# Will this change to a Trainium2 kernel pass its check?

The kernel runs 3 model parts in a row (granite350, mixerl, yuan) on the 8 cores of one Trainium2 chip. It is written with Tile and Bass and kept as a source tree under src/, which a build step joins into one file. The check builds it, runs it in the instruction-level simulator with the race detector on, and compares the outputs with a reference. The source before the change passes.

## The change

~~~diff
--- a/src/granite350/attention.py
+++ b/src/granite350/attention.py
@@ -9,22 +9,22 @@
 def run(S, nc, k):
     m, c, ar = k.g, k.consts, k.arena
     k.attn = st = State()
-    for q, mark in enumerate(keys.turn(S, nc, k, 0, 4)):
-        st.ready[q] = [mark]
+    st.ready = dict(enumerate(keys.turn(S, nc, k, 0, 4)))
     warm.keep(S, nc, k, 6, 6)
     st.vx_ready = keys.values(S, nc, k)
     for t, zeros in zip(scores.ORDER, (0, 5, 3, 4)):
         scores.unit(S, nc, k, 0, t)
         warm.keep(S, nc, k, 6, zeros)
-    S.pe.wait(*st.ready[1][0])
+    for mark in st.ready[1]:
+        S.pe.wait(*mark)
     scores.rows(S, nc, k, 0)
     nothing = lambda: None
     for kv in range(4):
         u = [lambda t=t: scores.unit(S, nc, k, kv + 1, t) for t in scores.ORDER]
         rows = lambda: scores.rows(S, nc, k, kv + 1)
         between = [
-            [nothing, u[0], lambda: project(S, nc, k), u[1], lambda: (u[2](), u[3]()), rows],
-            [nothing, lambda: turn(S, nc, k), u[0], u[1], lambda: (u[2](), u[3]()), rows],
+            [nothing, u[0], u[1], lambda: (u[2](), u[3]()), lambda: project(S, nc, k), rows],
+            [nothing, nothing, lambda: turn(S, nc, k), u[0], u[1], lambda: (u[2](), u[3](), rows())],
             [nothing, u[0], u[1], u[2], u[3], rows],
             [nothing, lambda: flip(S, nc, k, 0), nothing, nothing, nothing, nothing],
         ][kv]
@@ -40,7 +40,7 @@
 def turn(S, nc, k):
     st = k.attn
     S.pe.wait(S.dve, st.max_done[7])
-    marks = keys.turn(S, nc, k, 1, 0)
+    marks = sum(keys.turn(S, nc, k, 1, 0), [])
     marks += [query.turn(S, nc, k, kv, kv, st.rotated) for kv in (2, 3)]
     st.ready[2] = st.ready[3] = marks
 def flip(S, nc, k, kp):
--- a/src/granite350/front.py
+++ b/src/granite350/front.py
@@ -15,7 +15,7 @@
     S.dve.mark(nc.vector.memset(m.kT[64:128], 0.0))
     S.pe.wait(S.pool, ident)
     S.pe.wait(S.dve, zeros)
-    warm.keep(S, nc, k, 5, 16)
+    warm.keep(S, nc, k, 5, 8)
     S.dve.settle(nc.vector.tensor_copy(c.cols[:, 0:16], c.gains[0][:]))
     ss = norms.square_sum(S, nc, m.junk0[:], m.x[:], k.ss1)
     S.pool.wait(S.act, ss)
@@ -34,6 +34,7 @@
     for h in range(2):
         S.pe.wait(S.dve, flipped[h])
         done = accumulate(S, nc, ar.bank(2)[:, 0:256], [(m.hT[:, i, :], w[:, i, :]) for i in range(4 * h, 4 * h + 4)], first=h == 0, last=h == 1)
+    warm.keep(S, nc, k, 5, 20)
     S.dve.wait(S.pe, done)
     S.dve.wait(S.pool, r1)
     a, b = m.rope_a[:, 0:256], m.rope_b[:, 0:256]
--- a/src/granite350/keys.py
+++ b/src/granite350/keys.py
@@ -5,15 +5,19 @@
     bank = k.arena.bank(bank).bitcast(BF)
     srcs = [m.kall[:, b, 128 * kp : 128 * kp + 128] for b in range(8)]
     t = transpose.blocks(S, nc, c.ident, [bank[:, 128 * b : 128 * b + 128] for b in range(8)], srcs)
-    marks = []
-    for q, (line, copy) in enumerate(((S.act, nc.scalar.copy), (S.dve, nc.vector.tensor_copy))):
-        line.wait(S.pe, t)
+    marks = [[], []]
+    for q in range(2):
         dst = m.kT[0:64, 2 * kp + q].rearrange("p b t -> p (b t)")
-        marks.append((line, line.mark(copy(dst, bank[64 * q : 64 * q + 64, :]))))
+        for h, (line, copy) in enumerate(((S.act, nc.scalar.copy), (S.dve, nc.vector.tensor_copy))):
+            half = slice(512 * h, 512 * h + 512)
+            line.wait(S.pe, t)
+            marks[q].append((line, line.mark(copy(dst[:, half], bank[64 * q : 64 * q + 64, half]))))
     return marks
 def values(S, nc, k):
-    m = k.g
-    done = S.pool.mark(nc.gpsimd.tensor_copy(m.vx[:, :, :, 0:64], m.vall[:].rearrange("p j (k e) -> p j k e", k=4)))
+    m, done = k.g, []
+    for kp in range(2):
+        src = m.vall[:, :, 128 * kp : 128 * kp + 128].rearrange("p j (k e) -> p j k e", k=2)
+        done += [S.pool.mark(nc.gpsimd.tensor_copy(m.vx[:, :, 2 * kp : 2 * kp + 2, 0:64], src))] * 2
     S.leave(S.pool, m.vx, m.vall)
     return done
 
--- a/src/granite350/order.py
+++ b/src/granite350/order.py
@@ -8,15 +8,15 @@
     own = [(nc.sync, tile, k.sems[n], [(tile[:], src[:].unsqueeze(0).broadcast_to((128, 128)))]) for n, (tile, src) in k.rows.items()]
     x, cos, sin = (front.own_rows(k, n, t) for n, t in (("x", g.x), ("cos", k.cos), ("sin", k.sin)))
     rows_to_all = dict(repeat="R (j i) f -> S (i R) j f", sizes={"i": 16})
-    k.stream.batch(gains[0], x, "w_k", cos, sin, "w_v")
+    k.stream.batch(gains[0], x, "w_k", cos, sin, "w_q0")
     with k.beats.section("granite_front") as S:
         front.run(S, nc, k)
     ex.send(g.kall[:], g.kr[:], **rows_to_all)
+    k.stream.batch("w_q1", sent=(g.kr,))
     with k.beats.section("granite_query") as S:
         query.run(S, nc, k)
     ex.send(g.vall[:], g.v[:], **rows_to_all)
-    k.stream.batch("w_q1", sent=(g.kr, g.v))
-    k.stream.batch("w_o1", gains[1], rows, *own, "y_in1", behind=(g.kall, g.vall))
+    k.stream.batch("w_o1", gains[1], rows, *own, "y_in1", behind=(g.kall, g.vall), sent=(g.v,))
     with k.beats.section("granite_own") as S:
         attention.run(S, nc, k)
         mixout.run(S, nc, k)
--- a/src/granite350/probs.py
+++ b/src/granite350/probs.py
@@ -36,7 +36,7 @@
     m, st = k.g, k.attn
     q = len(PACKS) * kv + i
     out = context(k, kv)
-    S.pe.wait(S.pool, st.vx_ready)
+    S.pe.wait(S.pool, st.vx_ready[kv])
     S.pe.wait(S.act, st.exp_done[q])
     for b, at, n in spans(PACKS[i]):
         for t in range(4 - n, 4):
--- a/src/granite350/query.py
+++ b/src/granite350/query.py
@@ -7,11 +7,11 @@
     S.pool.settle(nc.gpsimd.memset(m.kT[64:65], 1.0))
     S.leave(S.pool, m.kT)
     S.dve.wait(S.pe, project(S, nc, k, 0, 0))
+    warm.keep(S, nc, k, 5, 4)
     w_v = k.stream.tiles["w_v"]
     S.act.wait(S.pe, accumulate(S, nc, ar.bank(3)[:, 0:256], [(m.hT[:, i, :], w_v[:, i, :]) for i in range(8)]))
     S.act.mark(nc.scalar.activation(m.v[:], ar.bank(3)[:, 0:256], ACT.Copy, scale=k.r1))
     S.leave(S.act, m.v)
-    warm.keep(S, nc, k, 5, 6)
     S.dve.settle(products(nc, k, 0, 0))
     ready = (S.dve, S.dve.mark(combine(nc.vector, k, 0)))
     for kv in range(2):
~~~

## Review

The change splits key and value copies, names w_q0 instead of w_v in the first stream batch, places the w_q1 batch before the query section, and reorders attention work. This listing is to show which files exist under src and so where the helpers may lie.

~~~text
$ wc -l src/*
    1 src/NAME
  206 src/build.py
   41 src/common/arena.py
   59 src/common/consts.py
   41 src/common/exchange.py
    5 src/common/matmul.py
   20 src/common/norms.py
    7 src/common/reduce.py
   38 src/common/section.py
   35 src/common/stream.py
    4 src/common/transpose.py
    5 src/common/types.py
   11 src/common/warm.py
   58 src/granite350/attention.py
    7 src/granite350/config.py
   48 src/granite350/front.py
   18 src/granite350/keys.py
   52 src/granite350/mixout.py
  100 src/granite350/mlp.py
   36 src/granite350/order.py
   63 src/granite350/plan.py
   55 src/granite350/probs.py
   45 src/granite350/query.py
   13 src/granite350/rope.py
   29 src/granite350/scores.py
   11 src/main.py
   73 src/mixerl/channels.py
    5 src/mixerl/config.py
   17 src/mixerl/fold.py
   10 src/mixerl/hand.py
   43 src/mixerl/order.py
    7 src/mixerl/output.py
   39 src/mixerl/plan.py
   37 src/mixerl/tokens.py
   19 src/results.py
   12 src/schedule.py
   44 src/setup.py
    5 src/yuan/config.py
   13 src/yuan/fold.py
   71 src/yuan/hidden.py
   34 src/yuan/norm.py
   24 src/yuan/order.py
    8 src/yuan/output.py
   40 src/yuan/plan.py
 1509 total
~~~

The listing showed src/common/arena.py with 41 lines. The hazards are PSUM bank sharing and the kT and vx half copies. How does arena.py define the banks?

~~~text
$ cat -n src/common/arena.py | sed -n '1,41p'
1	from src.common.types import F32, U8
2	SLOT, SLOTS = 8192, 13
3	RING, CONST, RECV, WORK = 0, 106496, 110592, 163328
4	END = 212832
5	CELLS = dict(
6	    x=2048, y0=2048, hT=2048, rope_a=4096, rope_b=4096, kr=512, v=512, qr=2048, vx=4160, kT=8192, qT=4096, p=4096,
7	    mixT=2048, mixN=2048, small=512, small2=512, xs=2080, xo=2080, part=2048,
8	)
9	class Arena:
10	    def __init__(self, nc, stack):
11	        self.nc = nc
12	        self.base = -(-nc.sbuf_base // 32) * 32
13	        stack.enter_context(nc.sbuf_tensor("arena", [128, END], U8))
14	        at, self.cells = WORK, {}
15	        for name, size in CELLS.items():
16	            self.cells[name] = (at, at + size)
17	            at += size
18	        assert at <= END, at
19	        self.pairs = [nc.alloc_psum_tensor(f"pair{i}", [128, 1024], F32) for i in range(4)]
20	    def place(self, name, shape, dtype, offset):
21	        return self.nc.alloc_sbuf_tensor_at(name, list(shape), dtype, offset=self.base + offset)
22	    def cell(self, cell, name, shape, dtype, at=0, wide=False):
23	        a, b = self.cells[cell]
24	        size = 4 if dtype == F32 else 2
25	        for d in shape[1:]:
26	            size *= d
27	        assert wide or a + at + size <= b, (name, at, size)
28	        return self.place(name, shape, dtype, a + at)
29	    def bank(self, i):
30	        return self.pairs[i // 2][:, 512 * (i % 2) : 512 * (i % 2) + 512]
31	class Region:
32	    def __init__(self, arena, start, end):
33	        self.arena, self.at, self.end = arena, start, end
34	    def __call__(self, name, shape, dtype, size):
35	        n = size
36	        for d in shape[1:]:
37	            n *= d
38	        t = self.arena.place(name, shape, dtype, self.at)
39	        self.at += -(-n // 32) * 32
40	        assert self.at <= self.end, (name, self.at, self.end)
41	        return t
~~~

The diff moves calls inside attention.run, in the between lists. What does the whole original attention.py show of the between lists, of project and turn and of the marks that they wait on?

~~~text
$ cat -n src/granite350/attention.py | sed -n '1,58p'
1	from src.common import transpose, warm
2	from src.common.types import ACT, BF
3	from src.granite350 import keys, probs, query, scores
4	class State:
5	    def __init__(self):
6	        self.ready, self.vx_ready, self.packs = {}, 0, 0
7	        self.max_done, self.rows_done, self.exp_done, self.values_done = {}, {}, {}, {}
8	        self.normed, self.bank_free, self.mix_ready = {}, {}, {}
9	def run(S, nc, k):
10	    m, c, ar = k.g, k.consts, k.arena
11	    k.attn = st = State()
12	    for q, mark in enumerate(keys.turn(S, nc, k, 0, 4)):
13	        st.ready[q] = [mark]
14	    warm.keep(S, nc, k, 6, 6)
15	    st.vx_ready = keys.values(S, nc, k)
16	    for t, zeros in zip(scores.ORDER, (0, 5, 3, 4)):
17	        scores.unit(S, nc, k, 0, t)
18	        warm.keep(S, nc, k, 6, zeros)
19	    S.pe.wait(*st.ready[1][0])
20	    scores.rows(S, nc, k, 0)
21	    nothing = lambda: None
22	    for kv in range(4):
23	        u = [lambda t=t: scores.unit(S, nc, k, kv + 1, t) for t in scores.ORDER]
24	        rows = lambda: scores.rows(S, nc, k, kv + 1)
25	        between = [
26	            [nothing, u[0], lambda: project(S, nc, k), u[1], lambda: (u[2](), u[3]()), rows],
27	            [nothing, lambda: turn(S, nc, k), u[0], u[1], lambda: (u[2](), u[3]()), rows],
28	            [nothing, u[0], u[1], u[2], u[3], rows],
29	            [nothing, lambda: flip(S, nc, k, 0), nothing, nothing, nothing, nothing],
30	        ][kv]
31	        probs.head(S, nc, k, kv, between)
32	    nc.scalar.preload_act_table(ACT.Silu)
33	    S.leave(S.pe, m.hT, k.stream.tiles["w_q1"], m.kall, m.kT, m.qT, m.mrow, m.vx, m.qr, m.mixN, c.ident, c.mask, c.maskT, c.zeros, *m.p)
34	    S.leave(S.act, m.kT, m.qT, *m.p)
35	    S.leave(S.dve, m.kT, m.qT, m.mrow, m.mixN, m.mixT, m.small, m.rope_a, m.rope_b, k.cos, k.sin)
36	    S.leave(S.pool, m.qr, m.rope_a, m.rope_b)
37	def project(S, nc, k):
38	    st = k.attn
39	    st.bank_free[1], st.rotated = query.second(S, nc, k, 7)
40	def turn(S, nc, k):
41	    st = k.attn
42	    S.pe.wait(S.dve, st.max_done[7])
43	    marks = keys.turn(S, nc, k, 1, 0)
44	    marks += [query.turn(S, nc, k, kv, kv, st.rotated) for kv in (2, 3)]
45	    st.ready[2] = st.ready[3] = marks
46	def flip(S, nc, k, kp):
47	    m, c, st = k.g, k.consts, k.attn
48	    S.pe.wait(S.dve, st.max_done[15])
49	    S.pe.wait(S.dve, st.normed[2 * kp + 1])
50	    marks = []
51	    for half, (line, copy) in enumerate(((S.act, nc.scalar.copy), (S.dve, nc.vector.tensor_copy))):
52	        bank = k.arena.bank(2 * kp + half).bitcast(BF)
53	        srcs = [m.mixN[:, kp, t].rearrange("p a e -> p (a e)") for t in (2 * half, 2 * half + 1)]
54	        line.wait(S.pe, transpose.blocks(S, nc, c.ident, [bank[:, 0:128], bank[:, 128:256]], srcs))
55	        src = bank[:, 0:256].rearrange("p (j g i) -> p g j i", j=4, g=4)
56	        out = m.mixT[:, kp].rearrange("p g (j i) -> p g j i", j=8)[:, :, 4 * half : 4 * half + 4, :]
57	        marks.append((line, line.mark(copy(out, src))))
58	    st.mix_ready[kp] = marks
~~~

The diff changes the vx_ready wait in probs.py and the order of hooks called between packs. How does the original probs.py call the between hooks, and which banks and marks does it use?

~~~text
$ cat -n src/granite350/probs.py | sed -n '1,55p'
1	from src.common.types import ACT, ALU
2	from src.granite350 import config as C
3	PACKS = ((0,), (1,), (2, 6), (3, 7), (4, 5))
4	def spans(pack):
5	    at = 0
6	    for b in pack:
7	        yield b, at, 4 - b // 2
8	        at += 128 * (4 - b // 2)
9	def head(S, nc, k, kv, between):
10	    st = k.attn
11	    S.pe.wait(S.act, st.rows_done[kv])
12	    for i, pack in enumerate(PACKS):
13	        between[i]()
14	        _scores(S, nc, k, kv, pack)
15	        if i:
16	            _values(S, nc, k, kv, i - 1)
17	    between[-1]()
18	    _values(S, nc, k, kv, len(PACKS) - 1)
19	    _normalize(S, nc, k, kv)
20	def _scores(S, nc, k, kv, pack):
21	    m, c, st = k.g, k.consts, k.attn
22	    q = st.packs
23	    bank = k.arena.bank(4 + q % 2)
24	    S.pe.wait(S.act, st.exp_done.get(q - 2, 0))
25	    for b, at, n in spans(pack):
26	        rhs = m.qT[:, kv, 2 * (b // 2) :].rearrange("p j g i -> p (j g i)")
27	        nc.tensor.matmul(bank[:, at : at + 128 * n], lhsT=m.kT[:, kv, b, :], rhs=rhs, start=True, stop=False)
28	        last = nc.tensor.matmul(bank[:, at : at + 128], lhsT=c.ident[:], rhs=c.maskT[:, b % 2, :], start=False, stop=True)
29	    S.act.wait(S.pe, S.pe.mark(last))
30	    S.act.wait(S.pe, st.values_done.get(q - 4, 0))
31	    st.exp_done[q] = S.act.mark(nc.scalar.activation(m.p[q % 4][:], bank, ACT.Exp, scale=C.SCORE_SCALE))
32	    st.packs += 1
33	def context(k, kv):
34	    return k.arena.bank(6 + kv % 2)[:, 0:260].rearrange("p (t e) -> p t e", t=4)
35	def _values(S, nc, k, kv, i):
36	    m, st = k.g, k.attn
37	    q = len(PACKS) * kv + i
38	    out = context(k, kv)
39	    S.pe.wait(S.pool, st.vx_ready)
40	    S.pe.wait(S.act, st.exp_done[q])
41	    for b, at, n in spans(PACKS[i]):
42	        for t in range(4 - n, 4):
43	            a = at + 128 * (t - 4 + n)
44	            first, end = b + t == 0, i == len(PACKS) - 1 and (b, t) == (5, 3)
45	            last = nc.tensor.matmul(out[:, t, :], lhsT=m.p[q % 4][:, a : a + 128], rhs=m.vx[:, b, kv, :], start=first, stop=end)
46	    st.values_done[q] = S.pe.mark(last)
47	def _normalize(S, nc, k, kv):
48	    m, st = k.g, k.attn
49	    out = context(k, kv)
50	    S.dve.wait(S.pe, st.values_done[len(PACKS) * kv + len(PACKS) - 1])
51	    inv = m.small[:, 48 + 4 * (kv % 2) : 52 + 4 * (kv % 2)]
52	    S.dve.settle(nc.vector.reciprocal(inv, out[:, :, 64]))
53	    mul = nc.vector.tensor_tensor(m.mixN[:, kv // 2, :, kv % 2, :], out[:, :, 0:64], inv.unsqueeze(2).broadcast_to((128, 4, 64)), op=ALU.mult)
54	    st.normed[kv] = S.dve.mark(mul)
55	    st.bank_free[kv + 2] = (S.dve, st.normed[kv])
~~~

The diff moves warm.keep in query.run, and turn calls query.turn. Which banks and waits does the original query.py use?

~~~text
$ cat -n src/granite350/query.py | sed -n '1,45p'
1	from src.common import transpose, warm
2	from src.common.matmul import accumulate
3	from src.common.types import ACT, BF
4	from src.granite350 import rope
5	def run(S, nc, k):
6	    m, ar = k.g, k.arena
7	    S.pool.settle(nc.gpsimd.memset(m.kT[64:65], 1.0))
8	    S.leave(S.pool, m.kT)
9	    S.dve.wait(S.pe, project(S, nc, k, 0, 0))
10	    w_v = k.stream.tiles["w_v"]
11	    S.act.wait(S.pe, accumulate(S, nc, ar.bank(3)[:, 0:256], [(m.hT[:, i, :], w_v[:, i, :]) for i in range(8)]))
12	    S.act.mark(nc.scalar.activation(m.v[:], ar.bank(3)[:, 0:256], ACT.Copy, scale=k.r1))
13	    S.leave(S.act, m.v)
14	    warm.keep(S, nc, k, 5, 6)
15	    S.dve.settle(products(nc, k, 0, 0))
16	    ready = (S.dve, S.dve.mark(combine(nc.vector, k, 0)))
17	    for kv in range(2):
18	        turn(S, nc, k, kv, 6 + kv, ready)
19	    S.leave(S.pe, m.hT, m.qr, k.consts.ident, k.consts.zeros, *ar.pairs, k.stream.tiles["w_q0"], w_v)
20	    S.leave(S.dve, m.rope_a, m.rope_b, m.qr, m.qT, m.small, k.cos, k.sin, ar.pairs[0], ar.pairs[3])
21	    S.leave(S.act, m.qT, m.small, ar.pairs[1], ar.pairs[3])
22	def second(S, nc, k, bank):
23	    S.dve.wait(S.pe, project(S, nc, k, 1, bank))
24	    emptied = S.dve, S.dve.mark(products(nc, k, 1, bank))
25	    S.pool.wait(*emptied)
26	    return emptied, (S.pool, S.pool.mark(combine(nc.gpsimd, k, 1)))
27	def project(S, nc, k, n, bank):
28	    wq = k.stream.tiles[f"w_q{n}"]
29	    return accumulate(S, nc, k.arena.bank(bank), [(k.g.hT[:, i, :], wq[:, i, :]) for i in range(8)])
30	def products(nc, k, n, bank):
31	    half = slice(512 * n, 512 * n + 512)
32	    return rope.products(nc, k, k.arena.bank(bank), k.g.rope_a[:, half], k.g.rope_b[:, half])
33	def combine(eng, k, n):
34	    half = slice(512 * n, 512 * n + 512)
35	    return rope.combine(eng, k.g.qr[:, half], k.g.rope_a[:, half], k.g.rope_b[:, half])
36	def turn(S, nc, k, kv, bank, ready):
37	    m, c = k.g, k.consts
38	    line, copy = ((S.act, nc.scalar.copy), (S.dve, nc.vector.tensor_copy))[kv % 2]
39	    bank = k.arena.bank(bank).bitcast(BF)
40	    S.pe.wait(*ready)
41	    srcs = [m.qr[:, 256 * kv + 64 * g : 256 * kv + 64 * g + 64] for g in range(4)]
42	    t = transpose.blocks(S, nc, c.ident, [bank[0:64, 128 * g : 128 * g + 128] for g in range(4)], srcs)
43	    line.wait(S.pe, t)
44	    src = bank[0:64, 0:512].rearrange("p (g j i) -> p g j i", g=4, i=16)
45	    return line, line.mark(copy(m.qT[0:64, kv].rearrange("p j g i -> p g j i"), src))
~~~

The reordered hooks call scores.unit at new points. Which PSUM banks do units and rows write in scores.py, and which waits precede them?

~~~text
$ cat -n src/granite350/scores.py | sed -n '1,29p'
1	from src.common.types import ALU, AX
2	ORDER = (3, 2, 1, 0)
3	def unit(S, nc, k, kv, t):
4	    m, c, st = k.g, k.consts, k.attn
5	    u, turn = 4 * kv + t, 4 * kv + ORDER.index(t)
6	    pair, n = k.arena.pairs[turn % 2], 256 * (t + 1)
7	    S.pe.wait(S.dve, st.max_done.get(turn - 2, 0))
8	    for mark in st.ready[kv]:
9	        S.pe.wait(*mark)
10	    lhsT = m.qT[:, kv, 2 * t : 2 * t + 2].rearrange("p j g i -> p (j g i)")
11	    keys = m.kT[:, kv].rearrange("p b t -> p (b t)")
12	    for a in range(0, n, 512):
13	        b = min(a + 512, n)
14	        nc.tensor.matmul(pair[:, a:b], lhsT=lhsT, rhs=keys[:, a:b], start=True, stop=b < n)
15	    diag = pair[:, 256 * t : n]
16	    last = nc.tensor.matmul(diag, lhsT=c.ident[:], rhs=c.mask[:].rearrange("p b t -> p (b t)"), start=False, stop=True)
17	    S.dve.wait(S.pe, S.pe.mark(last))
18	    inst = nc.vector.tensor_reduce(m.mrow[:, u : u + 1], pair[:, 0:n], axis=AX.X, op=ALU.max, negate=True)
19	    st.max_done[turn] = S.dve.mark(inst)
20	def rows(S, nc, k, kv):
21	    m, c, st = k.g, k.consts, k.attn
22	    out = k.arena.bank(6 + kv % 2)[0:1, :]
23	    S.pe.wait(*st.bank_free.get(kv, (S.dve, 0)))
24	    S.pe.wait(S.dve, st.max_done[4 * kv + 3])
25	    for t in range(4):
26	        u = 4 * kv + t
27	        last = nc.tensor.matmul(out[:, 128 * t : 128 * t + 128], lhsT=m.mrow[:, u : u + 1], rhs=c.ident[:], start=True, stop=True)
28	    S.act.wait(S.pe, S.pe.mark(last))
29	    st.rows_done[kv] = S.act.mark(nc.scalar.copy(m.qT[64:65, kv].rearrange("p j g i -> p (j g i)"), out))
~~~

Every bank wait in scores and probs stays explicit. The diff replaces the two copies of keys.turn by four and the single copy of keys.values by two. What does the original keys.py show of the sources of these copies?

~~~text
$ cat -n src/granite350/keys.py | sed -n '1,18p'
1	from src.common import transpose
2	from src.common.types import BF
3	def turn(S, nc, k, kp, bank):
4	    m, c = k.g, k.consts
5	    bank = k.arena.bank(bank).bitcast(BF)
6	    srcs = [m.kall[:, b, 128 * kp : 128 * kp + 128] for b in range(8)]
7	    t = transpose.blocks(S, nc, c.ident, [bank[:, 128 * b : 128 * b + 128] for b in range(8)], srcs)
8	    marks = []
9	    for q, (line, copy) in enumerate(((S.act, nc.scalar.copy), (S.dve, nc.vector.tensor_copy))):
10	        line.wait(S.pe, t)
11	        dst = m.kT[0:64, 2 * kp + q].rearrange("p b t -> p (b t)")
12	        marks.append((line, line.mark(copy(dst, bank[64 * q : 64 * q + 64, :]))))
13	    return marks
14	def values(S, nc, k):
15	    m = k.g
16	    done = S.pool.mark(nc.gpsimd.tensor_copy(m.vx[:, :, :, 0:64], m.vall[:].rearrange("p j (k e) -> p j k e", k=4)))
17	    S.leave(S.pool, m.vx, m.vall)
18	    return done
~~~

In attention, PE may now read vx for kv 0 while Pool still writes kv 2 and 3. Which pages speak of the race detector?

~~~text
$ grep -rnE 'race detector|detect_race|race_detect|bounding' docs
(library or docs, not printed)
~~~

The search pointed to docs/trainium-docs/memories/02-psum.md line 206: unordered accesses of two engines to one bank and quadrant conflict. keys.turn now has ACT and DVE read both halves of the same partitions of one bank; is a pair of reads exempt?

~~~text
$ cat -n docs/trainium-docs/memories/02-psum.md | sed -n '176,225p'
(library or docs, not printed)
~~~

The page answers that reads are not exempt: the ACT and DVE pair is named, disjoint columns included, and the detector guards bank and quadrant. Where does the library describe PsumBankConflict?

~~~text
$ grep -rnE 'PsumBankConflict|psum_bank_conflict|bank_conflict' lib/concourse
(library or docs, not printed)
~~~

The grep pointed to lib/concourse/race_detector.pyi line 44, where PsumBankConflict is a kind of RaceCondition, and to race_detector.py line 12. Do the stub lines around it say which pairs of accesses are reported and whether reads count?

~~~text
$ cat -n lib/concourse/race_detector.pyi | sed -n '1,80p'
(library or docs, not printed)
~~~

The stub answers the question: the detector reports two engines in one PSUM bank and one 32-partition quadrant without an order, reads included and bytes irrelevant. In the changed keys.turn, ACT and DVE read partitions 0 to 63 and then 64 to 127 of bank 4 after the same PE mark, with no wait between them. Does the check report this as a race?

## Verdict

1. The change splits the key copies by column, splits the vx copy and reorders hooks in attention.run.
2. Before, keys.py lines 9-12 gave ACT partitions 0-63 and DVE partitions 64-127 of the bank: different quadrants, so no order was needed.
3. Now each q gives ACT columns 0-511 and DVE columns 512-1023 of the same 64 partitions. arena.bank is 512 F32 columns, thus 1024 BF columns, one bank. In keys.turn both engines wait for PE mark t and not for each other. race_detector.pyi lines 44-49 report unordered engines in one bank and quadrant, reads included, bytes irrelevant. This weighs most and should fire at bank 4 for kp 0, likely first.
4. Bank reuse holds: scores.unit waits all ready[kv] marks and run waits both ready[1] marks before bank 4 is reused; turn waits max_done[7] for banks 0, 2 and 3; scores.rows waits bank_free[1] for bank 7.
5. vx halves have their own Pool marks, which probs._values waits for; the bytes are disjoint, although detector granularity for strides was not read.

Forecast: data race.

## The check

~~~text
tile_stack_granite350_mixerl_yuan.py: 42 modules, 1351 lines
E   concourse.bass_interp.WorkerRaceCondition: Worker process crashed during simulation: 1 (exit code 1), 2 (exit code 1), 3 (exit code 1), 4 (exit code 1), 5 (exit code 1), 6 (exit code 1), 8 (exit code 1)
E   Worker 1 raised bass_rust.PsumBankConflict: PSUM bank conflict (core 0): Activation READ(pair2) and the earlier DVE READ(pair2) both use PSUM bank 4, partitions 0-31, and nothing orders them: the earlier instruction is DVE instruction #18 and engine Activation is only synchronized with DVE instructions through #17. Two engines may not access one 2048-byte PSUM bank within the same 32-partition quadrant at the same time, reads included and whether or not their bytes overlap (here partitions 0-63 on DVE and 0-63 on Activation): the bank is one single-ported RAM per partition and the hardware does not arbitrate. On trn2 the NEFF runs to completion and NRT reports TRAINIUM_NC_ERROR_TYPE_PSUM_COLLISION (NRT_EXEC_COMPLETED_WITH_ERR, code 1004), a colliding read can return corrupted data and a colliding Activation or DVE write is mostly dropped; measured for every pairing of a PE write, an Activation read or write and a DVE read or write in one block, clean across quadrants and across banks. Order the two with a semaphore wait, or put them on different banks. (neuron-cc's scheduler fenc
E   Prior Instruction I-464 : DVE TensorCopy wait:S[DMAHOSTGEN1_88]>=16 out=[dt.bfloat16@timed_kernel/g_kT_107_set+512:[[4096, 64], [1, 512]]] in=[dt.bfloat16@pair2_set+512:[[2048, 64], [1, 512]]]  update:S[dve1]++1 layer=timed_kernel
E   Current Instruction I-462 : ACT TensorCopy wait:S[DMAHOSTGEN1_88]>=16 out=[dt.bfloat16@timed_kernel/g_kT_107_set:[[4096, 64], [1, 512]]] in=[dt.bfloat16@pair2_set:[[2048, 64], [1, 512]]]  update:S[act1]++1 layer=timed_kernel
E   Prior READ AP: PhysicalAccessPattern(ap=[[2048, 64], [1, 512]], offset=512, dtype=dt.bfloat16, dynamic_ap_info=None, memref='pair2', memsetref='pair2_set', shape_register=None, bass_ap=None)
E   Current READ AP: PhysicalAccessPattern(ap=[[2048, 64], [1, 512]], offset=0, dtype=dt.bfloat16, dynamic_ap_info=None, memref='pair2', memsetref='pair2_set', shape_register=None, bass_ap=None)
E   Prior Instruction Traceback:
E     File "test_sim_stack_granite350_mixerl_yuan.py", line 1161, in test_tile_stack_granite350_mixerl_yuan
E       _rtest()
E     File "test_sim_stack_granite350_mixerl_yuan.py", line 867, in test_tile_stack_granite350_mixerl_yuan
E       _ret = tile_stack_granite350_mixerl_yuan_kernel(tc, ins, outs)
E     File "src/main.py:11, in tile_stack_granite350_mixerl_yuan_kernel
E       schedule__run(tc, ins, outs)
E     File "src/schedule.py:9, in schedule__run
E       granite350_order__run(k)
E     File "src/granite350/order.py:21, in granite350_order__run
E       granite350_attention__run(S, nc, k)
E     File "src/granite350/attention.py:12, in granite350_attention__run
E       st.ready = dict(enumerate(granite350_keys__turn(S, nc, k, 0, 4)))
E     File "src/granite350/keys.py:14, in granite350_keys__turn
E       marks[q].append((line, line.mark(copy(dst[:, half], bank[64 * q : 64 * q + 64, half]))))
E   Current Instruction Traceback:
E     File "test_sim_stack_granite350_mixerl_yuan.py", line 1161, in test_tile_stack_granite350_mixerl_yuan
E       _rtest()
E     File "test_sim_stack_granite350_mixerl_yuan.py", line 867, in test_tile_stack_granite350_mixerl_yuan
E       _ret = tile_stack_granite350_mixerl_yuan_kernel(tc, ins, outs)
E     File "src/main.py:11, in tile_stack_granite350_mixerl_yuan_kernel
E       schedule__run(tc, ins, outs)
E     File "src/schedule.py:9, in schedule__run
E       granite350_order__run(k)
E     File "src/granite350/order.py:21, in granite350_order__run
E       granite350_attention__run(S, nc, k)
E     File "src/granite350/attention.py:12, in granite350_attention__run
E       st.ready = dict(enumerate(granite350_keys__turn(S, nc, k, 0, 4)))
E     File "src/granite350/keys.py:14, in granite350_keys__turn
E       marks[q].append((line, line.mark(copy(dst[:, half], bank[64 * q : 64 * q + 64, half]))))
E   (The other workers' errors are in this exception's `raised`, and on stderr.)
1 failed
~~~

## Finding the cause

The check answers that a race is reported: the ACT read at keys.py:14 and the earlier DVE read use bank 4, partitions 0-31, unordered. A cure may give each column half a bank of its own. Which lines of src/granite350 name a bank or pair, so that users of banks 1 and 5 near keys.turn are seen?

~~~text
$ grep -rnE 'bank\(|pairs\[|\.pairs|warm\.keep|keys\.turn' src/granite350
src/granite350/query.py:10:    warm.keep(S, nc, k, 5, 4)
src/granite350/query.py:12:    S.act.wait(S.pe, accumulate(S, nc, ar.bank(3)[:, 0:256], [(m.hT[:, i, :], w_v[:, i, :]) for i in range(8)]))
src/granite350/query.py:13:    S.act.mark(nc.scalar.activation(m.v[:], ar.bank(3)[:, 0:256], ACT.Copy, scale=k.r1))
src/granite350/query.py:19:    S.leave(S.pe, m.hT, m.qr, k.consts.ident, k.consts.zeros, *ar.pairs, k.stream.tiles["w_q0"], w_v)
src/granite350/query.py:20:    S.leave(S.dve, m.rope_a, m.rope_b, m.qr, m.qT, m.small, k.cos, k.sin, ar.pairs[0], ar.pairs[3])
src/granite350/query.py:21:    S.leave(S.act, m.qT, m.small, ar.pairs[1], ar.pairs[3])
src/granite350/query.py:29:    return accumulate(S, nc, k.arena.bank(bank), [(k.g.hT[:, i, :], wq[:, i, :]) for i in range(8)])
src/granite350/query.py:32:    return rope.products(nc, k, k.arena.bank(bank), k.g.rope_a[:, half], k.g.rope_b[:, half])
src/granite350/query.py:39:    bank = k.arena.bank(bank).bitcast(BF)
src/granite350/probs.py:23:    bank = k.arena.bank(4 + q % 2)
src/granite350/probs.py:34:    return k.arena.bank(6 + kv % 2)[:, 0:260].rearrange("p (t e) -> p t e", t=4)
src/granite350/mlp.py:12:    S.leave(S.pe, m.xs, *[k.stream.tiles[f"{w}{h}"] for w in ("w_gate", "w_up") for h in range(2)], *ar.pairs)
src/granite350/mlp.py:13:    S.leave(S.dve, m.small, *m.hid, *m.sg, *ar.pairs)
src/granite350/mlp.py:14:    S.leave(S.act, m.small, *m.sg, *ar.pairs)
src/granite350/mlp.py:37:            out = k.arena.bank(4 * b + 2 * q + n)
src/granite350/mlp.py:44:    bank = k.arena.bank(4 * (f // 2) + f % 2)
src/granite350/mlp.py:51:    bank = k.arena.bank(4 * (f // 2) + 2 + f % 2)
src/granite350/mlp.py:55:    out = k.arena.bank(f).bitcast(BF)
src/granite350/mlp.py:69:        mark = accumulate(S, nc, k.arena.bank(4 + 2 * b + n), pairs, first=f == 0, last=f == 1)
src/granite350/mlp.py:79:    S.dve.mark(nc.vector.scalar_tensor_tensor(m.x1[:, 0:512], ar.bank(4), C.RESIDUAL, m.x1[:, 0:512], op0=ALU.mult, op1=ALU.add))
src/granite350/mlp.py:84:            S.act.mark(nc.scalar.activation(m.part[:, half], ar.bank(6 + n), ACT.Copy, scale=C.RESIDUAL))
src/granite350/mlp.py:86:            S.dve.mark(nc.vector.tensor_scalar(m.part[:, half], ar.bank(6 + n), C.RESIDUAL, None, op0=ALU.mult))
src/granite350/mlp.py:90:    S.dve.mark(nc.vector.scalar_tensor_tensor(m.x1[:, 512:1024], ar.bank(5), C.RESIDUAL, m.x1[:, 512:1024], op0=ALU.mult, op1=ALU.add))
src/granite350/mlp.py:91:    S.leave(S.pe, m.xr, m.hidT, *m.hid, k.consts.ident, *[k.stream.tiles[f"w_down{h}"] for h in range(2)], *ar.pairs)
src/granite350/mlp.py:92:    S.leave(S.dve, m.xr, m.x1, m.hidT, *m.hid, *m.sg, *ar.pairs)
src/granite350/mlp.py:93:    S.leave(S.act, m.xr, m.hidT, *m.sg, *ar.pairs)
src/granite350/order.py:30:        S.act.wait(S.dve, c.turn_rows(S, nc, k.arena.bank(3)))
src/granite350/front.py:18:    warm.keep(S, nc, k, 5, 8)
src/granite350/front.py:25:        out = ar.bank(h).bitcast(BF)
src/granite350/front.py:31:    warm.keep(S, nc, k, 5, 3)
src/granite350/front.py:32:    c.turn_masks(S, nc, ar.bank(4), mask)
src/granite350/front.py:36:        done = accumulate(S, nc, ar.bank(2)[:, 0:256], [(m.hT[:, i, :], w[:, i, :]) for i in range(4 * h, 4 * h + 4)], first=h == 0, last=h == 1)
src/granite350/front.py:37:    warm.keep(S, nc, k, 5, 20)
src/granite350/front.py:41:    S.dve.settle(rope.products(nc, k, ar.bank(2)[:, 0:256], a, b))
src/granite350/front.py:42:    S.leave(S.dve, m.hT, c.gains[0], c.cols, c.mask, c.zeros, *ar.pairs[0:3])
src/granite350/front.py:46:    S.leave(S.pe, m.x, m.hT, w, c.ident, c.maskT, c.zeros, *ar.pairs[0:3])
src/granite350/mixout.py:18:            last = nc.tensor.matmul(ar.bank(4 + n), lhsT=m.mixT[:, kp, g, :], rhs=wo[:, g, 512 * n : 512 * n + 512], start=kp + g == 0, stop=kp == 1 and g == 3)
src/granite350/mixout.py:25:        rows.append(S.dve.mark(nc.vector.scalar_tensor_tensor(m.x1b[:, half], ar.bank(4 + n), C.RESIDUAL, m.x[:, half], op0=ALU.mult, op1=ALU.add)))
src/granite350/mixout.py:27:        out = ar.bank(6 + n).bitcast(BF)
src/granite350/mixout.py:35:        src = ar.bank(6 + n).bitcast(BF)[:, 0:512].rearrange("p (k t) -> p k t", k=4)
(49 lines in all)
~~~

The other workers' errors are said to be on stderr, and check.log holds the whole output. Do all the printed conflicts concern bank 4 and the keys.turn copies, or does another race or error name appear?

~~~text
$ grep -rnE 'raised|Conflict|SemaphoreRace|RaceCondition|deadlock|warning' check.log
421:E   concourse.bass_interp.WorkerRaceCondition: Worker process crashed during simulation: 1 (exit code 1), 2 (exit code 1), 3 (exit code 1), 4 (exit code 1), 5 (exit code 1), 6 (exit code 1), 8 (exit code 1)
422:E   Worker 1 raised bass_rust.PsumBankConflict: PSUM bank conflict (core 0): Activation READ(pair2) and the earlier DVE READ(pair2) both use PSUM bank 4, partitions 0-31, and nothing orders them: the earlier instruction is DVE instruction #18 and engine Activation is only synchronized with DVE instructions through 
462:E   (The other workers' errors are in this exception's `raised`, and on stderr.)
~~~

check.log prints one conflict, that of worker 1 (core 0), which names bank 4, partitions 0-31 and two reads of pair2; the errors of the other workers are not printed. The grep of src/granite350 was cut at 40 of 49 lines, so its list is not complete; the waits of scores.py, probs.py and attention.py were read. Does the kernel pass when each column half has its own bank?

The message names an Activation read and an earlier DVE read of pair2 in PSUM bank 4, partitions 0-31, both from keys.py line 14 through attention.py line 12. keys.turn transposes eight blocks into one bank, and both engines then wait for the same PE mark and for nothing of each other. Before the change ACT read partitions 0-63 and DVE read 64-127, so their quadrants differed. The inner loop over h that the change added gives both engines the same 64 partitions, in column halves 0-511 and 512-1023 of the same bank. Disjoint columns do not help, because the detector counts bank and quadrant, reads included. The patch gives the halves separate banks: 4 and 5 for kp 0, 0 and 1 for kp 1.

~~~diff
--- a/src/granite350/keys.py
+++ b/src/granite350/keys.py
@@ -2,16 +2,16 @@
 from src.common.types import BF
 def turn(S, nc, k, kp, bank):
     m, c = k.g, k.consts
-    bank = k.arena.bank(bank).bitcast(BF)
+    banks = [k.arena.bank(bank + h).bitcast(BF) for h in range(2)]
     srcs = [m.kall[:, b, 128 * kp : 128 * kp + 128] for b in range(8)]
-    t = transpose.blocks(S, nc, c.ident, [bank[:, 128 * b : 128 * b + 128] for b in range(8)], srcs)
+    t = transpose.blocks(S, nc, c.ident, [banks[b // 4][:, 128 * (b % 4) : 128 * (b % 4) + 128] for b in range(8)], srcs)
     marks = [[], []]
     for q in range(2):
         dst = m.kT[0:64, 2 * kp + q].rearrange("p b t -> p (b t)")
         for h, (line, copy) in enumerate(((S.act, nc.scalar.copy), (S.dve, nc.vector.tensor_copy))):
             half = slice(512 * h, 512 * h + 512)
             line.wait(S.pe, t)
-            marks[q].append((line, line.mark(copy(dst[:, half], bank[64 * q : 64 * q + 64, half]))))
+            marks[q].append((line, line.mark(copy(dst[:, half], banks[h][64 * q : 64 * q + 64, 0:512]))))
     return marks
 def values(S, nc, k):
     m, done = k.g, []
~~~

The kernel likely passes. ACT reads bank 4 or 0 and DVE reads bank 5 or 1. attention.run waits for both marks of ready[1] before probs reuses banks 4 and 5. turn waits for max_done[7] before it writes banks 0 and 1, and the next scores.unit waits for every mark of ready[2].

~~~text
tile_stack_granite350_mixerl_yuan.py: 42 modules, 1351 lines
Relative error of output 0 in the simulator: 1.542e-03
Relative error of output 1 in the simulator: 3.785e-03
Relative error of output 2 in the simulator: 4.892e-03
1 passed
~~~

The fix was run again with one part left out at a time (lines of the changed kernel):
- src/granite350/keys.py:5: needed; without it: E   NameError: name 'banks' is not defined
- src/granite350/keys.py:7: needed; without it: E   TypeError: 'int' object is not subscriptable
- src/granite350/keys.py:14: needed; without it: E   TypeError: 'int' object is not subscriptable

## Why

In the changed src/granite350/keys.py, keys.turn puts all eight transposed blocks into one PSUM bank, and for each q ACT copies columns 0-511 and DVE columns 512-1023 of the same 64 partitions. Both engines wait for the same PE mark t, and neither waits for the other's copy. The check stopped with PsumBankConflict: two reads of pair2, bank 4, partitions 0-31, unordered. The patch altered three lines of keys.py, giving ACT bank 4 or 0 and DVE bank 5 or 1; with the rest of the change kept, the kernel passed.

In these runs, the ACT and DVE key copies, which share one PE mark, failed when they read the same partitions of one bank in disjoint columns, and passed with different partition halves of one bank or with separate banks.

Read before the verdict: src/common/arena.py:1-41, src/granite350/attention.py:1-58, src/granite350/probs.py:1-55, src/granite350/query.py:1-45, src/granite350/scores.py:1-29, src/granite350/keys.py:1-18, docs/trainium-docs/memories/02-psum.md:176-225, lib/concourse/race_detector.pyi:1-80.
